# Will this change to a Trainium2 kernel pass its check?

The kernel runs 4 model parts in a row (lintf, samvit, mingru, tinystar) on the 8 cores of one Trainium2 chip. It is written with Tile and Bass and kept as a source tree under src/, which a build step joins into one file. The check builds it, runs it in the instruction-level simulator with the race detector on, and compares the outputs with a reference. The source before the change passes.

## The change

~~~diff
--- a/src/lintf/mlp.py
+++ b/src/lintf/mlp.py
@@ -27,6 +27,7 @@
     p.act.engine.preload_act_table(FN.Gelu_apprx_tanh)
     spin(p, 4, 6)
     h2 = norm(p, x1)
+    p.stream.through("s.own", after=h2[0])
     hid = up_gelu(p, t("l.hid"), t("l.h2T"), t("l.up"), t("l.cols"), C.BIAS_UP, (0, 1, 2, 3), h2, [p.stream.mark("l.up0", "l.up1", "l.up2", "l.up3")] * 4)
     steps = [(t("l.hid")[:, j, :], t("l.down")[:, j, :], hid[j], p.stream.mark(f"l.down{j // 8}")) for j in range(16)]
     m = chain(p, bank.ap, [bias_row(p, t("l.rows"), C.ROW_DOWN, ALL, 128)] + steps, bank.free, part="next")
--- a/src/mingru/mlp.py
+++ b/src/mingru/mlp.py
@@ -22,6 +22,7 @@
     xn = p.dve.after(m).scalar_tensor_tensor(t("m.xn2"), residual(p), root[:rows, :], t("m.gm"), ALU.mult, ALU.mult)
     (m,) = turn(p, t("m.xn2"), (0,), (FOUR,), xn)
     h2 = p.dve.after(m).tensor_copy(t("m.h2T"), bf16(p.bank[0])[:, 0 : 4 * rows].rearrange("p (k r) -> p k r", k=4))
+    p.stream.through("t.wv", after=h2)
     hid = []
     for c, (gb, ub) in enumerate(RING):
         for b, w in ((gb, t("m.gate")), (ub, t("m.up"))):
--- a/src/samvit/attend.py
+++ b/src/samvit/attend.py
@@ -47,6 +47,7 @@
     v = chain(p, vb.ap[:, 0:384], rows_by(t("s.hT"), t("s.wv"), slice(0, 384)) + [bias_row(p, t("s.rows"), C.ROW_V, slice(0, 384), 128)])
     v = p.dve.after(v).tensor_copy(t("s.v"), vb.ap[:, 0:384].rearrange("p (h f) -> p h f", h=6))
     vb.free = v
+    p.stream.through("t.kn", after=q)
     return [q, k], v
 def stage(p, side):
     return project(p, norm(p, side))
--- a/src/samvit/mlp.py
+++ b/src/samvit/mlp.py
@@ -44,6 +44,7 @@
     x1 = projected(p, heads)
     spin(p, 4, 6)
     h2, xh = norm(p, x1)
+    p.stream.through("m.wo", after=h2[0])
     hid = up_gelu(p, t("s.hid"), t("s.h2T"), t("s.up"), t("s.cols"), C.BIAS_UP, (0, 1, 6, 7), h2, [p.stream.mark("s.up0", "s.up1", "s.up2")] * 3)
     for c, out in enumerate(halves(p, PARTIAL)):
         steps = [bias_row(p, t("s.half"), C.ROW_DOWN, C.COLS[c], 128)]
--- a/src/schedule.py
+++ b/src/schedule.py
@@ -45,18 +45,18 @@
             nc.gpsimd.remote_dma_hostgen_rebase()
             k, mine = l_attend.stage(p)
             states = exchange.gather(p, "states", t("l.states"), t("l.mine").rearrange("p j f -> p (j f)"), mine)
-            p.stream.through("s.own", after=states.here)
+            p.stream.through("l.down1", after=states.here)
             y = l_mlp.stage(p, l_mix.stage(p, k, states))
             warm.spin(p, 0, 10)
             rows = exchange.swap(p, "rows", t("l.pair")[:, 0, :], t("l.pair")[:, 1, :], y)
-            p.stream.through("t.kn", after=rows.here)
+            p.stream.through("s.up2", after=rows.here)
         with p.section("samvit"):
             s_attend.prepare(p)
             qk, v = s_attend.stage(p, side)
             m_windows.prepare(p)
             mT = s_scores.stage(p, qk, v)
             heads = exchange.swap(p, "heads", t("s.other"), t("s.mT").rearrange("p j r -> p (j r)"), mT)
-            p.stream.through("m.wo", after=heads.here)
+            p.stream.through("s.down1", after=heads.here)
             s_mlp.early(p, mT)
             part = s_mlp.stage(p, heads)
             halves = exchange.scatter(p, "halves", t("s.halves"), t("s.part"), part, "R (m S j) c -> S (R m j) c", m=4, j=4)
@@ -67,29 +67,31 @@
             piece, y1 = m_windows.stage(p, None)
             pieces = exchange.gather(p, "pieces", t("m.pieces"), t("m.piece").rearrange("p k r -> p (k r)"), piece)
             p.stream.through("m.up", after=pieces.here)
-            exchange.to_first(p, "outs", [(p.gathered["y0"], t("l.pair")[:, 1, :]), (p.gathered["y1"], t("m.y1"))], y1)
             warm.spin(p, 1, 9)
             g = m_scan.stage(p, pieces)
             trail = exchange.scatter(p, "trail", t("m.gT"), t("m.g"), g)
-            p.stream.through("t.down", after=trail.here)
+            p.stream.through("m.down", after=trail.here)
             m_mlp.early(p)
             warm.spin(p, 1, 6)
             m_mlp.stage(p, trail)
+            exchange.to_first(p, "outs", [(p.gathered["y0"], t("l.pair")[:, 1, :]), (p.gathered["y1"], t("m.y1"))], y1)
         with p.section("tinystar"):
             t_query.prepare(p)
+            p.stream.through("t.vn")
             q, kv = t_query.stage(p)
+            exchange.gather(p, "y2", p.gathered["y2"], t("m.y2"), None)
             mT = t_attend.stage(p, q, *kv)
             h2 = t_mlp.project(p, mT)
             h2s = exchange.gather(p, "h2s", t("t.h2s"), t("t.h2T").rearrange("p k r -> p (k r)"), h2)
+            warm.spin(p, 6, 8)
             p.stream.hold(h2s.here)
         with tc.If(core == 0):
             outputs.by_rank(p, p.outs[0], p.gathered["y0"])
             outputs.by_fours(p, p.outs[1], p.gathered["y1"], 0, 16, 0)
+            outputs.by_fours(p, p.outs[2], p.gathered["y2"], 7, 3, 0)
+            outputs.by_fours(p, p.outs[2], p.gathered["y2"], 0, 7, 3)
         with p.section("tinystar_mlp"):
             shares = exchange.scatter(p, "shares", t("t.shares"), t("t.part"), t_mlp.stage(p, h2s), "R p (S c) -> S p R c")
-            exchange.gather(p, "y2", p.gathered["y2"], t("m.y2"), None)
             exchange.gather(p, "all", t("t.all"), t("t.y"), t_total.stage(p, shares))
-        outputs.by_fours(p, p.outs[2], p.gathered["y2"], 7, 3, 0)
-        outputs.by_fours(p, p.outs[2], p.gathered["y2"], 0, 7, 3)
         nc.scalar.dma_start(out=p.outs[3], in_=t("t.all").rearrange("p s c -> p (s c)"))
 
--- a/src/tinystar/query.py
+++ b/src/tinystar/query.py
@@ -33,6 +33,7 @@
     m, src = turned(p, t("t.xn")[:, 0:512], REPEATED, 0, xn)
     hT = affine(p, t("t.hT"), src, C.TILES_A, C.GAIN_A, C.BIAS_A, [m, p.cols_t])
     p.bank[0].free = hT
+    p.stream.through("t.down", after=hT)
     q, qb = None, p.bank[1]
     for j in range(6):
         q = chain(p, qb.ap[:, j * B : j * B + B], cols_by(t("t.hT"), t("t.wq"), slice(j * 128, j * 128 + 128)), hT)
--- a/src/tinystar/total.py
+++ b/src/tinystar/total.py
@@ -1,6 +1,8 @@
-from src.common.isa import ALU, X
+from src.common.mm import chain
+from src.tinystar import config as C
 def stage(p, shares):
-    t = p.t
-    m = p.dve.after(shares.there).tensor_reduce(t("t.sum"), t("t.shares").rearrange("p r c -> p c r"), X, ALU.add)
-    return p.dve.after(m).tensor_copy(t("t.y"), t("t.sum"))
+    t, n, bank = p.t, C.TOTAL, p.bank[0]
+    out = bank.ap[:n, 0:n]
+    m = chain(p, out, [(t("ident")[:n, :n], t("t.shares")[:, r, :]) for r in range(8)], [shares.there, bank.free])
+    return p.dve.after(m).tensor_copy(t("t.y"), out)
 
~~~

## Review

The diff moves many calls of p.stream.through, adds one without the argument after ("t.vn" in src/schedule.py) and adds one with after=hT in src/tinystar/query.py. Starting from that name: where is through defined, and which calls of the stream, its marks and holds exist in the whole of src/ before the change?

~~~text
$ grep -rnE 'stream\b|def (through|hold|mark)' src
src/tinystar/query.py:61:    return k, p.stream.move(t("t.vn")[64:65, :, 5, :], t("t.vnew"), v)
src/tinystar/mlp.py:12:        x1 = chain(p, out, rows_by(t("t.mT"), t("t.wo"), C.COLS[c]), [mT, p.stream.mark("t.wo")], part="next")
src/tinystar/mlp.py:25:    hid = up_gelu(p, t("t.hid"), x, t("t.up"), t("t.cols"), C.BIAS_UP, (0, 1, 2), h2s.there, [p.stream.mark("t.up")] * 3, per_bank=1)
src/tinystar/mlp.py:28:        steps = [(t("t.sel"), t("t.x1")[:, C.COLS[c]]), bias_row(p, t("t.eighth"), C.ROW_DOWN, C.COLS[c], C.TOTAL)] + [(t("t.hid")[:, j, :], t("t.down")[:, j, C.COLS[c]], hid[j], p.stream.mark("t.down")) for j in range(3)]
src/tinystar/loads.py:3:from src.common.stream import Batch
src/samvit/mlp.py:23:        x1 = chain(p, out, [(other[:, k, :], t("s.far")[:, k, C.COLS[c]]) for k in range(3)], [heads.there, p.stream.mark("s.far")], part="next")
src/samvit/mlp.py:47:    hid = up_gelu(p, t("s.hid"), t("s.h2T"), t("s.up"), t("s.cols"), C.BIAS_UP, (0, 1, 6, 7), h2, [p.stream.mark("s.up0", "s.up1", "s.up2")] * 3)
src/samvit/mlp.py:50:        steps += [(t("s.hid")[:, j, :], t("s.down")[:, j, C.COLS[c]], hid[j], p.stream.mark(f"s.down{j // 6}")) for j in range(12)]
src/samvit/loads.py:2:from src.common.stream import Batch
src/schedule.py:32:        p.stream.add(batches)
src/schedule.py:37:        p.stream.add(l_loads.batches(p))
src/schedule.py:41:            p.stream.through("l.up0")
src/schedule.py:48:            p.stream.through("s.own", after=states.here)
src/schedule.py:52:            p.stream.through("t.kn", after=rows.here)
src/schedule.py:59:            p.stream.through("m.wo", after=heads.here)
src/schedule.py:63:            p.stream.through("m.gate", after=halves.here)
src/schedule.py:69:            p.stream.through("m.up", after=pieces.here)
src/schedule.py:74:            p.stream.through("t.down", after=trail.here)
src/schedule.py:84:            p.stream.hold(h2s.here)
src/common/stream.py:16:    def through(self, name, after=None):
src/common/stream.py:23:    def hold(self, mark):
src/common/stream.py:43:    def mark(self, *names):
src/common/program.py:4:from src.common.stream import Stream
src/common/program.py:20:        self.stream = Stream(self)
src/common/program.py:33:            self.stream.begin()
src/common/program.py:36:            self.stream.finish(done)
src/mingru/mlp.py:18:    x1 = chain(p, residual(p), rows_by(t("m.gT"), t("m.wo"), ALL), [trail.there, p.stream.mark("m.wo")], part="next")
src/mingru/mlp.py:30:                m = chain(p, p.bank[b].ap[:, n * rows : n * rows + rows], [(w[:, k, j * 128 : j * 128 + 128], t("m.h2T")[:, k, :]) for k in range(4)], [h2, p.stream.mark("m.gate", "m.up"), p.bank[b].free])
src/mingru/mlp.py:35:    steps = [(t("m.hid")[:, j, :], t("m.down")[:, j, :], hid[j // 4], p.stream.mark("m.down")) for j in range(12)]
src/mingru/loads.py:1:from src.common.stream import Batch
src/mingru/scan.py:15:    mf, mu, my = chain(p, f, over(t("m.wf")), [pieces.there, p.stream.mark("m.wf", "m.wu", "m.wy"), [p.bank[b].free for b in (4, 5, 6)]]), chain(p, u, over(t("m.wu"))), chain(p, y, over(t("m.wy")))
src/lintf/mix.py:15:        m = chain(p, bank.ap[:, s], steps, p.stream.mark("l.wq"))
src/lintf/mix.py:51:    return chain(p, p.bank[RESIDUAL].ap, rows_by(p.t("l.mT"), p.t("l.wo"), ALL), [mT, p.stream.mark("l.wo")], part="next")
src/lintf/mlp.py:30:    hid = up_gelu(p, t("l.hid"), t("l.h2T"), t("l.up"), t("l.cols"), C.BIAS_UP, (0, 1, 2, 3), h2, [p.stream.mark("l.up0", "l.up1", "l.up2", "l.up3")] * 4)
src/lintf/mlp.py:31:    steps = [(t("l.hid")[:, j, :], t("l.down")[:, j, :], hid[j], p.stream.mark(f"l.down{j // 8}")) for j in range(16)]
src/lintf/loads.py:1:from src.common.stream import Batch
src/lintf/attend.py:11:    root = statistics(p, t("l.x"), [ALL], t("stat"), t("mean"), t("root")[:, 0:1], C.EPS, p.stream.mark("l.x"))
src/lintf/attend.py:13:    ready = columns(p, cols, [(t("l.wide"), FOUR), (t("l.tall"), [ALL_128])], 7, p.stream.mark("l.vec"), p.act)
src/lintf/attend.py:28:    biases = [p.ident_ready, p.stream.mark("l.rows")]
src/lintf/attend.py:31:    k = chain(p, kb.ap, rows_by(t("l.hT"), t("l.wk"), ALL) + [bias_row(p, rows, C.ROW_K, ALL, 128)], [hT, biases, p.stream.mark("l.wk")])
(41 lines in all)
~~~

The grep points to src/common/stream.py lines 16, 23 and 43 for through, hold and mark, and to src/tinystar/query.py line 61 for a use of move. From that file: in what order are the batches issued, which queue and semaphore does each take, and what do hold, move and mark guarantee when batches are issued earlier?

~~~text
$ cat -n src/common/stream.py | sed -n '1,60p'
1	from src.common.lanes import Mark
2	RING = 24
3	class Batch:
4	    def __init__(self, name, loads, queue="sync"):
5	        self.name, self.loads, self.queue = name, loads, queue
6	class Stream:
7	    def __init__(self, program):
8	        self.nc = program.nc
9	        self.ring = [program.tc.alloc_semaphore(f"load{i}") for i in range(RING)]
10	        self.order, self.issued = [], 0
11	        self.begin()
12	    def begin(self):
13	        self.count, self.live, self.done = [0] * RING, {}, []
14	    def add(self, batches):
15	        self.order += batches
16	    def through(self, name, after=None):
17	        self.hold(after)
18	        while True:
19	            batch = self.order.pop(0)
20	            self.issue(batch)
21	            if batch.name == name:
22	                return
23	    def hold(self, mark):
24	        if mark is not None:
25	            self.nc.sync.wait_ge(mark.sem, mark.count)
26	    def issue(self, batch):
27	        slot = self.issued % RING
28	        self.issued += 1
29	        engine = getattr(self.nc, batch.queue)
30	        if self.count[slot]:
31	            engine.wait_ge(self.ring[slot], self.count[slot])
32	        for dst, src in batch.loads:
33	            engine.dma_start(out=dst, in_=src).then_inc(self.ring[slot], 16)
34	        self.count[slot] += 16 * len(batch.loads)
35	        mark = self.live[batch.name] = Mark(self.ring[slot], self.count[slot])
36	        self.done += [(mark, dst) for dst, _ in batch.loads]
37	        return mark
38	    def move(self, dst, src, ready):
39	        self.nc.scalar.wait_ge(ready.sem, ready.count)
40	        mark = self.issue(Batch("move", [(dst, src)], "scalar"))
41	        self.done.append((mark, src))
42	        return mark
43	    def mark(self, *names):
44	        return [self.live.get(n) for n in names]
45	    def finish(self, done):
46	        for mark, ap in self.done:
47	            t = ap.tensor
48	            done.setdefault((mark.sem, mark.count), []).append(t[tuple(slice(None) for _ in t.shape)])
~~~

The grep points to src/schedule.py lines 32 to 84, where the diff moves most of its calls. From that file: in what order do the sections, the exchanges and the batch lists stand before the change?

~~~text
$ cat -n src/schedule.py | sed -n '1,80p'
1	from contextlib import ExitStack
2	from src.common import consts, exchange, outputs, slots, warm
3	from src.common.program import Program
4	from src.lintf import attend as l_attend
5	from src.lintf import loads as l_loads
6	from src.lintf import mix as l_mix
7	from src.lintf import mlp as l_mlp
8	from src.lintf import plan as l_plan
9	from src.mingru import loads as m_loads
10	from src.mingru import mlp as m_mlp
11	from src.mingru import plan as m_plan
12	from src.mingru import scan as m_scan
13	from src.mingru import windows as m_windows
14	from src.samvit import attend as s_attend
15	from src.samvit import loads as s_loads
16	from src.samvit import mlp as s_mlp
17	from src.samvit import plan as s_plan
18	from src.samvit import scores as s_scores
19	from src.tinystar import attend as t_attend
20	from src.tinystar import keys as t_keys
21	from src.tinystar import loads as t_loads
22	from src.tinystar import mlp as t_mlp
23	from src.tinystar import plan as t_plan
24	from src.tinystar import query as t_query
25	from src.tinystar import total as t_total
26	PLAN = [*consts.PLAN, *slots.PLAN, *l_plan.PLAN, *s_plan.PLAN, *m_plan.PLAN, *t_plan.PLAN]
27	def fill(p, core):
28	    first, second = s_loads.batches(p, core)
29	    m_own, m_late = m_loads.batches(p)
30	    vec, kn, vn, t_first, t_late = t_loads.batches(p, core)
31	    for batches in (first, [kn], second, m_own, m_late, [vec], t_first, [vn], t_late):
32	        p.stream.add(batches)
33	def run(tc, ins, outs):
34	    with ExitStack() as stack, tc.manual_schedule():
35	        p = Program(tc, ins, outs, PLAN, stack)
36	        t, nc = p.t, p.nc
37	        p.stream.add(l_loads.batches(p))
38	        side = nc.vector.snap(nc.vector.partition_id() // 4)
39	        p.gathered = slots.gathered(p)
40	        with p.section("lintf"):
41	            p.stream.through("l.up0")
42	            core = nc.sync.partition_id()
43	            fill(p, core)
44	            consts.make(p)
45	            nc.gpsimd.remote_dma_hostgen_rebase()
46	            k, mine = l_attend.stage(p)
47	            states = exchange.gather(p, "states", t("l.states"), t("l.mine").rearrange("p j f -> p (j f)"), mine)
48	            p.stream.through("s.own", after=states.here)
49	            y = l_mlp.stage(p, l_mix.stage(p, k, states))
50	            warm.spin(p, 0, 10)
51	            rows = exchange.swap(p, "rows", t("l.pair")[:, 0, :], t("l.pair")[:, 1, :], y)
52	            p.stream.through("t.kn", after=rows.here)
53	        with p.section("samvit"):
54	            s_attend.prepare(p)
55	            qk, v = s_attend.stage(p, side)
56	            m_windows.prepare(p)
57	            mT = s_scores.stage(p, qk, v)
58	            heads = exchange.swap(p, "heads", t("s.other"), t("s.mT").rearrange("p j r -> p (j r)"), mT)
59	            p.stream.through("m.wo", after=heads.here)
60	            s_mlp.early(p, mT)
61	            part = s_mlp.stage(p, heads)
62	            halves = exchange.scatter(p, "halves", t("s.halves"), t("s.part"), part, "R (m S j) c -> S (R m j) c", m=4, j=4)
63	            p.stream.through("m.gate", after=halves.here)
64	        with p.section("mingru"):
65	            m_scan.prepare(p)
66	            t_keys.turn(p, range(0, 12), (4, 5, 6, 7), t_keys.double(p))
67	            piece, y1 = m_windows.stage(p, None)
68	            pieces = exchange.gather(p, "pieces", t("m.pieces"), t("m.piece").rearrange("p k r -> p (k r)"), piece)
69	            p.stream.through("m.up", after=pieces.here)
70	            exchange.to_first(p, "outs", [(p.gathered["y0"], t("l.pair")[:, 1, :]), (p.gathered["y1"], t("m.y1"))], y1)
71	            warm.spin(p, 1, 9)
72	            g = m_scan.stage(p, pieces)
73	            trail = exchange.scatter(p, "trail", t("m.gT"), t("m.g"), g)
74	            p.stream.through("t.down", after=trail.here)
75	            m_mlp.early(p)
76	            warm.spin(p, 1, 6)
77	            m_mlp.stage(p, trail)
78	        with p.section("tinystar"):
79	            t_query.prepare(p)
80	            q, kv = t_query.stage(p)
~~~

The stream file showed that issue takes ring slots in turn, waits on the engine of the batch's own queue, and that move writes from the scalar queue with no wait on an earlier load of its destination. The schedule file showed through("t.down") in mingru, at line 74. From src/tinystar/query.py: which loaded tiles are read with no mark, and does the move into t.vn wait for the t.vn load?

~~~text
$ cat -n src/tinystar/query.py | sed -n '1,62p'
1	from src.common.isa import ALU, FN
2	from src.common.mm import bias_col, bias_row, chain, cols_by, rows_by
3	from src.common.norm import centred, statistics
4	from src.common.turn import bf16
5	from src.common.vectors import JOINED, REPEATED, SIX, columns
6	from src.tinystar import config as C
7	B = C.SEQS
8	def prepare(p):
9	    t, pool = p.t, p.pool
10	    parts = [(t("t.wide"), JOINED), (t("t.wide"), SIX), (t("t.tall"), [slice(0, 128)])]
11	    p.cols_t = columns(p, t("t.cols"), parts, 7, None, p.act)
12	    pool.tensor_copy(t("t.swap")[:, 0:64], t("ident")[:, 64:128])
13	    pool.tensor_copy(t("t.swap")[:, 64:128], t("ident")[:, 0:64])
14	    pool.tensor_copy(t("t.sel"), t("t.pick"))
15	    p.act.engine.preload_act_table(FN.Exp)
16	    p.zeros = [pool.memset(t("t.qq"), 0.0), pool.memset(t("t.pr")[:, :, 1, 320:384], 0.0)]
17	def affine(p, out, src, tiles, gain, bias, mark):
18	    four = p.t("t.cols")[:, tiles : tiles + 24].rearrange("p (k v) -> p k v", v=4)
19	    column = lambda v: four[:, :, v : v + 1].to_broadcast([128, 6, B])
20	    m = p.dve.after(mark).tensor_tensor(p.t("t.hf"), src, column(gain), ALU.mult)
21	    return p.dve.after(m).tensor_tensor(out, p.t("t.hf"), column(bias), ALU.add)
22	def turned(p, xn, tiles, bank, mark):
23	    dst = bf16(p.bank[bank])[:, 0 : 6 * B]
24	    for n, s in enumerate(tiles):
25	        lane = p.pe.after(mark, p.bank[bank].free)
26	        m = (lane if n == 5 else lane.quiet).transpose(dst[:, n * B : n * B + B], xn[:, s], p.t("ident")[:B, :B])
27	    return m, dst.rearrange("p (k r) -> p k r", k=6)
28	def stage(p):
29	    t, cols = p.t, p.t("t.cols")
30	    x = t("m.y2")[:B, :]
31	    root = statistics(p, x, C.CHUNKS, t("stat"), t("mean"), t("root")[:, 0:1], C.EPS, None)
32	    xn = centred(p, t("t.xn")[:, 0:512], x, t("mean"), t("root")[:, 0:1], root)
33	    m, src = turned(p, t("t.xn")[:, 0:512], REPEATED, 0, xn)
34	    hT = affine(p, t("t.hT"), src, C.TILES_A, C.GAIN_A, C.BIAS_A, [m, p.cols_t])
35	    p.bank[0].free = hT
36	    q, qb = None, p.bank[1]
37	    for j in range(6):
38	        q = chain(p, qb.ap[:, j * B : j * B + B], cols_by(t("t.hT"), t("t.wq"), slice(j * 128, j * 128 + 128)), hT)
39	    out = qb.ap[:, 0 : 6 * B].rearrange("p (k r) -> p k r", k=6)
40	    bias = cols[:, C.BIAS_Q : C.BIAS_Q + 6].rearrange("p (k a) -> p k a", a=1).to_broadcast([128, 6, B])
41	    q = p.dve.after(q).tensor_tensor(t("t.hf"), out, bias, ALU.add)
42	    q = p.dve.after(q).tensor_scalar(t("t.qT"), t("t.hf"), C.SCALE, None, ALU.mult)
43	    s = chain(p, p.bank[0].ap[:, 0 : 6 * B], [(t("t.swap"), t("t.qT").rearrange("p k r -> p (k r)"))], [q, p.bank[0].free])
44	    swapped = p.bank[0].ap[:, 0 : 6 * B].rearrange("p (k r) -> p k r", k=6)
45	    marks = []
46	    for lo, even, odd in ((0, t("t.qT"), swapped), (64, swapped, t("t.qT"))):
47	        for first, src in ((0, even), (6, odd)):
48	            dst, part = t("t.qq")[lo : lo + 64, :, first : first + 6], src[lo : lo + 64, :, :].rearrange("p k r -> p r k")
49	            marks.append(p.act.after(s, p.zeros).copy(dst, part) if src is swapped else p.dve.after(s, p.zeros).tensor_copy(dst, part))
50	    p.bank[0].free = marks
51	    return marks, new_entries(p, hT)
52	def new_entries(p, hT):
53	    t, rows = p.t, p.t("t.rows")
54	    kb, vb = p.bank[2], p.bank[3]
55	    wk = t("t.wk").rearrange("p k a e -> p k (a e)")
56	    k = chain(p, kb.ap[:, 0:B], cols_by(t("t.hT"), wk, slice(0, 128)) + [bias_col(p, rows, C.ROW_K, slice(0, 128), B)], hT)
57	    v = chain(p, vb.ap[:B, 0:64], rows_by(t("t.hT"), t("t.wv"), slice(0, 64)) + [bias_row(p, rows, C.ROW_V, slice(0, 64), B)])
58	    k = p.act.after(k).copy(t("t.kT")[64:128, :, 2, 64], kb.ap[64:128, 0:B])
59	    v = p.act.after(v).copy(t("t.vnew"), vb.ap[:B, 0:64])
60	    kb.free = vb.free = v
61	    return k, p.stream.move(t("t.vn")[64:65, :, 5, :], t("t.vnew"), v)
~~~

Lines 31 to 57 of src/tinystar/query.py read t.wq, t.wk, t.wv and t.rows with no mark of their loads, and line 61 moves into t.vn[64:65, :, 5, :] waiting on v, not on a t.vn load. The grep named src/tinystar/loads.py as a user of Batch. Which names, slices and queues do its lists vec, kn, vn, first and late hold, and does t.vn's load cover row 64 of block 5?

~~~text
$ cat -n src/tinystar/loads.py | sed -n '1,60p'
1	import numpy as np
2	from concourse import bass
3	from src.common.stream import Batch
4	from src.common.vectors import tall_loads, tiled, wide_loads
5	from src.tinystar import config as C
6	def cache(p, core, name, tile):
7	    src = p.ins[f"tinystar_{name}_past"].rearrange("(m s j) o n e -> m s j (o n) e", m=3, s=8)
8	    loads = []
9	    for m in range(3):
10	        mine = src[m, bass.ds(core, 1), :, :, :].rearrange("s j n e -> (s j) n e")
11	        rows = slice(4 * m, 4 * m + 4)
12	        for part, first, deep in ((tile[0:64, rows, :, :], 0, 6), (tile[64:128, rows, 0:5, :], 384, 5)):
13	            keys = mine[:, first : first + 64 * deep, :].rearrange("j (p t) e -> p j t e", t=deep)
14	            loads.append((part, keys))
15	    return loads
16	def selection():
17	    out = np.zeros((8, 12, 96), np.float32)
18	    for r in range(8):
19	        for i in range(12):
20	            out[r, i, 32 * (i // 4) + 4 * r + i % 4] = 1
21	    return out
22	def batches(p, core):
23	    i, t = (lambda n: p.ins["tinystar_" + n]), p.t
24	    split = lambda tile, src: list(zip((tile[:, 0:4], tile[:, 4:6]), tiled(i(src), joined=True)))
25	    plain = lambda name, src: Batch("t." + name, [(t("t." + name), i(src).rearrange("(k p) n -> p k n", p=128))])
26	    row = lambda n: i(n).rearrange("(a n) -> a n", a=1)
27	    table = p.nc.inline_tensor(selection(), name="row_selection")
28	    own = [
29	        Batch("t.vec", wide_loads([i(n) for n in C.WIDE], t("t.wide")) + tall_loads([i(n) for n in C.TALL], t("t.tall")) + [
30	            (t("t.rows")[0:1, :], row("b_o")),
31	            (t("t.rows")[1:2, :], row("b_down")),
32	            (t("t.rows")[2:3, 0:64], row("b_k")),
33	            (t("t.rows")[2:3, 64:128], row("b_k")),
34	            (t("t.rows")[3:4, 0:64], row("b_v")),
35	            (t("t.pick"), table[bass.ds(core, 1), :, :].rearrange("a i n -> (a i) n")),
36	        ]),
37	        Batch("t.kn", cache(p, core, "k", t("t.kn"))),
38	        Batch("t.vn", cache(p, core, "v", t("t.vn"))),
39	    ]
40	    wk = [pair for a in range(2) for pair in split(t("t.wk")[:, :, a, :], "w_k")]
41	    first = [Batch("t.wq", split(t("t.wq"), "w_q")), Batch("t.wk", wk), Batch("t.wv", split(t("t.wv"), "w_v"))]
42	    return *own, first, [plain("wo", "w_o"), Batch("t.up", [(t("t.up"), tiled(i("w_up")))]), plain("down", "w_down")]
~~~

Line 61 of src/tinystar/query.py returns k and the mark of the move into t.vn as a pair. The schedule, before and after the change, takes that pair as kv and unpacks it into t_attend.stage, from src/tinystar/attend.py. Which parts of t.vn does that file read, and is the read held by anything other than the mark of the move?

~~~text
$ cat -n src/tinystar/attend.py | sed -n '1,60p'
1	from src.common.isa import ALU, FN, X, XY
2	from src.common.turn import bf16
3	from src.common.warm import spin
4	from src.tinystar import config as C
5	from src.tinystar.residual import early
6	SIZES = (384, 321)
7	MIX = 2
8	def scores(p, g, q, k):
9	    t, pair = p.t, p.pairs[1 + g]
10	    for s in range(C.PER_GROUP):
11	        b, out = C.PER_GROUP * g + s, slice(C.PAD * s, C.PAD * s + C.PAD)
12	        for half in range(2):
13	            lo = 64 * half
14	            lane = p.pe.after(q, k, p.bank[2 + 2 * g].free, p.bank[3 + 2 * g].free)
15	            last = s == 3 and half == 1
16	            m = (lane if last else lane.quiet).matmul(pair[out, half, 0:384], t("t.qq")[lo : lo + 64, b, :], t("t.kT")[lo : lo + 64, b, :, :].rearrange("p i n -> p (i n)"), start=True, stop=True)
17	    return m
18	def highest(p, g, m):
19	    return p.dve.after(m).tensor_reduce(p.t("t.top")[:, g : g + 1], p.pairs[1 + g][:, :, 0:384], XY, ALU.max, negate=True)
20	def raised(p, g, top):
21	    t, pair = p.t, p.pairs[1 + g]
22	    for half, n in enumerate(SIZES):
23	        m = p.act.after(top, p.zeros).activation(t("t.pr")[:, g, half, 0:n], pair[:, half, 0:n], FN.Exp, bias=t("t.top")[:, g : g + 1], accum_out=t("t.tot")[:, g, half : half + 1])
24	    p.bank[2 + 2 * g].free = p.bank[3 + 2 * g].free = m
25	    return m
26	def weights(p, g, m):
27	    t, bank = p.t, p.bank[g % 2]
28	    dst = bf16(bank)[:, 0:768].rearrange("p (j r) -> p j r", j=6)
29	    for j in range(6):
30	        lane = p.pe.after(m, bank.free)
31	        a = (j // 2) * 128
32	        k = (lane if j == 5 else lane.quiet).transpose(dst[:, j, :], t("t.pr")[:, g, j % 2, a : a + 128], t("ident"))
33	    bank.free = p.dve.after(k).tensor_copy(t("t.prT")[:, g, :, :], dst)
34	    return bank.free
35	def values(p, g, m, v):
36	    t, out = p.t, p.bank[MIX].ap[:, 64 * g : 64 * g + 64]
37	    for j in range(6):
38	        n = 128 if j < 5 else 65
39	        for s in range(C.PER_GROUP):
40	            b, rows = C.PER_GROUP * g + s, slice(C.PAD * s, C.PAD * s + C.PAD)
41	            lane = p.pe.after(m, v if j == 5 else None, p.bank[MIX].free)
42	            last = j == 5 and s == 3
43	            r = (lane if last else lane.quiet).matmul(out[rows, :], t("t.prT")[:n, g, j, rows], t("t.vn")[:n, b, j, :], start=j == 0, stop=j == 5)
44	    return r
45	def collected(p, m, inv):
46	    t, bank = p.t, p.bank[0]
47	    src = p.bank[MIX].ap[:, 0:192].rearrange("p (g e) -> p g e", g=3)
48	    d = p.dve.after(m, inv).tensor_tensor(t("t.mix"), src, t("t.inv").rearrange("p (g a) -> p g a", a=1).to_broadcast([128, 3, 64]), ALU.mult)
49	    p.bank[MIX].free = d
50	    dst = bf16(bank)[0:64, 0:384]
51	    for g in range(C.GROUPS):
52	        lane = p.pe.after(d, bank.free)
53	        k = (lane if g == 2 else lane.quiet).transpose(dst[:, 128 * g : 128 * g + 128], t("t.mix")[:, g, :], t("ident"))
54	    by_seq = dst.rearrange("p (b r) -> p b r", r=C.PAD)
55	    for par in range(2):
56	        d = p.dve.after(k).tensor_copy(t("t.mT")[64 * par : 64 * par + 64, :, :].rearrange("p j b -> p b j"), by_seq[:, :, 6 * par : 6 * par + 6])
57	    bank.free = d
58	    return d
59	def stage(p, q, k, v):
60	    groups = range(C.GROUPS)
~~~

The stream file showed begin clearing its counts and live marks, and the first grep showed src/common/program.py lines 33 and 36 calling begin and finish. What does a section boundary in src/common/program.py wait for, and do loads issued in one section complete before the next?

~~~text
$ cat -n src/common/program.py | sed -n '1,70p'
1	from contextlib import contextmanager
2	from src.common.arena import Arena
3	from src.common.lanes import EPOCH, Lane
4	from src.common.stream import Stream
5	class Bank:
6	    def __init__(self, ap):
7	        self.ap, self.free = ap, None
8	class Program:
9	    def __init__(self, tc, ins, outs, plan, stack):
10	        self.tc, self.nc = tc, tc.nc
11	        nc = tc.nc
12	        self.ins = {k: v[tuple(slice(None) for _ in v.shape)] for k, v in ins.items()}
13	        self.outs = [v[:, :] for v in outs]
14	        engines = dict(pe=nc.tensor, act=nc.scalar, dve=nc.vector, pool=nc.gpsimd)
15	        self.lanes = {k: Lane(k, e, tc.alloc_semaphore("lane_" + k)) for k, e in engines.items()}
16	        self.pe, self.act, self.dve, self.pool = (self.lanes[k] for k in engines)
17	        self.arena = Arena(tc, plan, stack)
18	        self.pairs = self.arena.pairs
19	        self.bank = [Bank(self.pairs[i // 2][:, i % 2, :]) for i in range(8)]
20	        self.stream = Stream(self)
21	        self.entered = False
22	    def t(self, name):
23	        return self.arena.ap(name)
24	    @contextmanager
25	    def section(self, name):
26	        done = {}
27	        EPOCH[0] += 1
28	        with self.tc.tile_critical(name=name, done=done):
29	            for lane in self.lanes.values():
30	                lane.begin()
31	            for bank in self.bank:
32	                bank.free = None
33	            self.stream.begin()
34	            self.finished, self.foreign = {}, []
35	            yield
36	            self.stream.finish(done)
37	            for sem, count, ap in self.foreign:
38	                done.setdefault((sem, count), []).append(whole(ap))
39	            for lane in self.lanes.values():
40	                assert lane.covered, f"{name}: the last instructions of {lane.name} raise nothing"
41	                if lane.count:
42	                    late = [whole(a) for n, a in lane.touched.items() if n not in self.finished]
43	                    done.setdefault((lane.sem, lane.count), []).extend(late)
44	            for tensor, mark in self.finished.values():
45	                done.setdefault((mark.sem, mark.count), []).append(tensor)
46	    def finish(self, ap, mark):
47	        self.finished[ap.tensor.name] = (whole(ap), mark)
48	def whole(ap):
49	    t = ap.tensor
50	    return t[tuple(slice(None) for _ in t.shape)]
~~~

Line 43 of src/tinystar/attend.py reads t.vn; for j below 5, line 41 passes m and the free mark of the bank, without v. src/common/program.py wraps each section in tile_critical, and Program takes Arena from src/common/arena.py. Hazards: t.vn or late t tiles loaded in their reading section; tiles loaded earlier over memory still held; through names popped out of order; y2, outs and output order; t.shares dtype in the new matmul. How does the arena place and release tiles?

~~~text
$ cat -n src/common/arena.py | sed -n '1,70p'
1	from concourse import mybir
2	from src.common.isa import BF16, F32
3	STAGES = ("l_attend", "l_mlp", "s_attend", "s_mlp", "m_scan", "m_gates", "m_mlp", "t_attend", "t_mlp", "t_sum")
4	SIZES = {
5	    "const": 18176,
6	    "w1": 49152,
7	    "w2": 61440,
8	    "w3": 11264,
9	    "w4": 27648,
10	    "recv": 17408,
11	    "act": 22528,
12	}
13	START = {}
14	for _name, _size in SIZES.items():
15	    START[_name] = sum(SIZES[k] for k in START)
16	TOTAL = sum(SIZES.values())
17	WIDTH = {BF16: 2, F32: 4}
18	def pack(region, start, span, items):
19	    out, at = [], start
20	    for name, shape, dtype in items:
21	        free = WIDTH[dtype]
22	        for n in shape[1:]:
23	            free *= n
24	        out.append((name, START[region] + at, free, shape, dtype, (STAGES.index(span[0]), STAGES.index(span[1]))))
25	        at += (free + 31) // 32 * 32
26	    assert at <= SIZES[region], f"{region}: {at} bytes packed, {SIZES[region]} in the region"
27	    return out
28	def check(plan):
29	    assert len({p[0] for p in plan}) == len(plan), "two tensors of one name"
30	    for i, (a, at, n, _, _, span) in enumerate(plan):
31	        for b, bt, m, _, _, other in plan[:i]:
32	            if at < bt + m and bt < at + n and span[0] <= other[1] and other[0] <= span[1]:
33	                raise AssertionError(f"{a} and {b} share bytes in one stage")
34	class Arena:
35	    def __init__(self, tc, plan, stack):
36	        check(plan)
37	        nc = self.nc = tc.nc
38	        base = (nc.sbuf_base + 63) // 64 * 64
39	        pad = base - nc.sbuf_base
40	        stack.enter_context(nc.sbuf_tensor("arena", [128, TOTAL + pad], mybir.dt.uint8))
41	        self.plan = {p[0]: p for p in plan}
42	        self.base, self.placed = base, {}
43	        self.pairs = [stack.enter_context(nc.psum_tensor(f"pair{i}", [128, 2, 512], F32)) for i in range(4)]
44	    def ap(self, name):
45	        if name not in self.placed:
46	            _, at, _, shape, dtype, _ = self.plan[name]
47	            self.placed[name] = self.nc.alloc_sbuf_tensor_at(name, list(shape), dtype, offset=self.base + at)
48	        t = self.placed[name]
49	        return t[tuple(slice(None) for _ in shape_of(t))]
50	def shape_of(t):
51	    return t.shape
~~~

The schedule file imports PLAN from consts, slots and the four plan files, and src/common/arena.py consumes it. Which names stand next to the tiles of the diff (t.vn, t.kn, s.up, s.down, t.y), and with which dtype?

~~~text
$ grep -rnE '"(t\.vn|t\.kn|t\.vnew|t\.shares|t\.y|t\.sum|ident|s\.up|s\.down|s\.own|s\.far|m\.wo|m\.down|m\.y2|l\.down|l\.up|t\.down|t\.up|t\.wo)|Batch\(f?"s\.|return first|y2' src
src/tinystar/query.py:12:    pool.tensor_copy(t("t.swap")[:, 0:64], t("ident")[:, 64:128])
src/tinystar/query.py:13:    pool.tensor_copy(t("t.swap")[:, 64:128], t("ident")[:, 0:64])
src/tinystar/query.py:26:        m = (lane if n == 5 else lane.quiet).transpose(dst[:, n * B : n * B + B], xn[:, s], p.t("ident")[:B, :B])
src/tinystar/query.py:30:    x = t("m.y2")[:B, :]
src/tinystar/query.py:59:    v = p.act.after(v).copy(t("t.vnew"), vb.ap[:B, 0:64])
src/tinystar/query.py:61:    return k, p.stream.move(t("t.vn")[64:65, :, 5, :], t("t.vnew"), v)
src/tinystar/total.py:4:    m = p.dve.after(shares.there).tensor_reduce(t("t.sum"), t("t.shares").rearrange("p r c -> p c r"), X, ALU.add)
src/tinystar/total.py:5:    return p.dve.after(m).tensor_copy(t("t.y"), t("t.sum"))
src/tinystar/mlp.py:12:        x1 = chain(p, out, rows_by(t("t.mT"), t("t.wo"), C.COLS[c]), [mT, p.stream.mark("t.wo")], part="next")
src/tinystar/mlp.py:25:    hid = up_gelu(p, t("t.hid"), x, t("t.up"), t("t.cols"), C.BIAS_UP, (0, 1, 2), h2s.there, [p.stream.mark("t.up")] * 3, per_bank=1)
src/tinystar/mlp.py:28:        steps = [(t("t.sel"), t("t.x1")[:, C.COLS[c]]), bias_row(p, t("t.eighth"), C.ROW_DOWN, C.COLS[c], C.TOTAL)] + [(t("t.hid")[:, j, :], t("t.down")[:, j, C.COLS[c]], hid[j], p.stream.mark("t.down")) for j in range(3)]
src/tinystar/plan.py:16:        ("t.kn", (128, 12, 6, 64), BF16),
src/tinystar/plan.py:17:        ("t.vn", (128, 12, 6, 64), BF16),
src/tinystar/plan.py:26:        ("t.wo", (128, 6, 768), BF16),
src/tinystar/plan.py:27:        ("t.up", (128, 6, 384), BF16),
src/tinystar/plan.py:28:        ("t.down", (128, 3, 768), BF16),
src/tinystar/plan.py:36:        ("t.vnew", (12, 64), BF16),
src/tinystar/plan.py:52:        ("t.y", (96, 96), BF16),
src/tinystar/plan.py:53:        ("t.sum", (96, 96), F32),
src/tinystar/loads.py:37:        Batch("t.kn", cache(p, core, "k", t("t.kn"))),
src/tinystar/loads.py:38:        Batch("t.vn", cache(p, core, "v", t("t.vn"))),
src/tinystar/loads.py:42:    return *own, first, [plain("wo", "w_o"), Batch("t.up", [(t("t.up"), tiled(i("w_up")))]), plain("down", "w_down")]
src/tinystar/attend.py:32:        k = (lane if j == 5 else lane.quiet).transpose(dst[:, j, :], t("t.pr")[:, g, j % 2, a : a + 128], t("ident"))
src/tinystar/attend.py:43:            r = (lane if last else lane.quiet).matmul(out[rows, :], t("t.prT")[:n, g, j, rows], t("t.vn")[:n, b, j, :], start=j == 0, stop=j == 5)
src/tinystar/attend.py:53:        k = (lane if g == 2 else lane.quiet).transpose(dst[:, 128 * g : 128 * g + 128], t("t.mix")[:, g, :], t("ident"))
src/tinystar/residual.py:10:        steps = [(t("ident")[:B, :B], t("m.y2")[:B, C.CHUNKS[c]]), bias_row(p, t("t.rows"), C.ROW_O, C.COLS[c], B)]
src/tinystar/keys.py:9:            src = t("t.kn")[:, b, 2 * i : 2 * i + 2, :].rearrange("p j e -> p (j e)")
src/tinystar/keys.py:10:            m = (lane if i == 2 else lane.quiet).transpose(dst[:, i * 128 : i * 128 + 128], src, t("ident"))
src/tinystar/keys.py:15:    return p.dve.tensor_copy(t("t.kn")[64:128, :, 5, :], t("t.kn")[0:64, :, 5, :])
src/samvit/mlp.py:16:        steps = [(t("ident"), x[:, C.CHUNKS[c]]), bias_row(p, t("s.rows"), C.ROW_O, cols, 128)]
src/samvit/mlp.py:17:        steps += [(t("s.mT")[:, k, :], t("s.own")[:, k, cols], mT) for k in range(3)]
src/samvit/mlp.py:23:        x1 = chain(p, out, [(other[:, k, :], t("s.far")[:, k, C.COLS[c]]) for k in range(3)], [heads.there, p.stream.mark("s.far")], part="next")
src/samvit/mlp.py:47:    hid = up_gelu(p, t("s.hid"), t("s.h2T"), t("s.up"), t("s.cols"), C.BIAS_UP, (0, 1, 6, 7), h2, [p.stream.mark("s.up0", "s.up1", "s.up2")] * 3)
src/samvit/mlp.py:50:        steps += [(t("s.hid")[:, j, :], t("s.down")[:, j, C.COLS[c]], hid[j], p.stream.mark(f"s.down{j // 6}")) for j in range(12)]
src/samvit/plan.py:16:        ("s.own", (128, 3, 768), BF16),
src/samvit/plan.py:17:        ("s.far", (128, 3, 768), BF16),
src/samvit/plan.py:18:        ("s.up", (128, 6, 1536), BF16),
src/samvit/plan.py:19:        ("s.down", (128, 12, 768), BF16),
src/samvit/scores.py:31:        m = (lane if j == 2 else lane.quiet).transpose(dst[:, j, :], t("s.pr")[:, par, j, :], t("ident"))
src/samvit/loads.py:7:    w = lambda name, src: Batch("s." + name, list(zip((t("s." + name)[:, 0:4, :], t("s." + name)[:, 4:6, :]), tiled(i(src), joined=True))))
(82 lines in all)
~~~

In src/schedule.py the exchange calls carry the marks here and there, and the diff moves gather y2 with no mark and to_first. From src/common/exchange.py: which engine and semaphores does a gather or to_first use, and does any of their waits stand behind the completion of a t.vn load?

~~~text
$ cat -n src/common/exchange.py | sed -n '1,80p'
1	from concourse.libnrt import CoreAddress, get_dma_mask_from_physical, logical_to_physical_core_id
2	from concourse.replica_groups import get_cc_xor_peer_info
3	from src.common.isa import GROUP
4	from src.common.lanes import Mark
5	CORES_PER_NODE = 128
6	TO_FIRST = 4 * 16 + 4 * 8
7	class Sent:
8	    def __init__(self, here, there):
9	        self.here, self.there = here, there
10	def _semaphores(p, name):
11	    return [p.tc.alloc_semaphore(f"{name}_{end}", fresh=True) for end in ("in", "out")]
12	def _track(p, arrived, n, dst, sent, m, src):
13	    p.foreign += [(arrived, n, dst), (sent, m, src)]
14	    return Sent(Mark(sent, m), Mark(arrived, n))
15	def flat(marks):
16	    if isinstance(marks, (list, tuple)):
17	        return [m for part in marks for m in flat(part)]
18	    return [] if marks is None else [marks]
19	def _broadcast(p, name, dst, src, ready, **how):
20	    arrived, sent = _semaphores(p, name)
21	    pool, last = p.nc.gpsimd, flat(ready)
22	    p.pool.after(last[:-1])
23	    if not p.entered:
24	        how["bir_kernel_barrier"], p.entered = GROUP, True
25	    trigger = pool.remote_dma_broadcast_einops(dst, src, remote_sem=arrived, local_sem=sent, **how)
26	    if last:
27	        trigger.wait_op(last[-1].sem, last[-1].count, "sem-ge")
28	    return _track(p, arrived, trigger.ins.remote_sem_inc(), dst, sent, pool.remote_dma_broadcast_local_sem_inc, src)
29	def gather(p, name, every, mine, ready):
30	    return _broadcast(p, name, every, mine, ready, repeat="R p f -> S p R f")
31	def scatter(p, name, out, mine, ready, pattern="R p S f -> S p R f", **sizes):
32	    return _broadcast(p, name, out, mine, ready, rearrange=pattern, sizes=sizes or None)
33	def swap(p, name, theirs, mine, ready):
34	    arrived, sent = _semaphores(p, name)
35	    pool = p.nc.gpsimd
36	    for arm in pool.switch_core_id(n=CORES_PER_NODE):
37	        peer = get_cc_xor_peer_info(arm.logical, 4)
38	        pool.wait_ge(ready.sem, ready.count)
39	        pool.remote_dma(theirs, mine, remote_sem=arrived, local_sem=sent, pid=peer.peer_pid, routing_id=peer.peer_routing_id, dma_engine_mask=peer.peer_dma_mask)
40	    n = bin(peer.peer_dma_mask).count("1")
41	    return _track(p, arrived, n, theirs, sent, n, mine)
42	def to_first(p, name, pieces, ready):
43	    arrived, sent = _semaphores(p, name)
44	    pool = p.nc.gpsimd
45	    for arm in pool.switch_core_id(n=CORES_PER_NODE):
46	        rank = arm.logical % 8
47	        here, there = (logical_to_physical_core_id(k) for k in (arm.logical, arm.logical - rank))
48	        first, mask = CoreAddress.from_physical(there), get_dma_mask_from_physical(here, there)
49	        for m in flat(ready):
50	            pool.wait_ge(m.sem, m.count)
51	        for gathered, mine in pieces:
52	            pool.remote_dma(gathered[:, rank, :], mine, remote_sem=arrived, local_sem=sent, pid=first.pnc, routing_id=first.rid, dma_engine_mask=mask)
53	        own = len(pieces) * bin(mask).count("1")
54	        if rank:
55	            pool.nop().then_inc(arrived, len(pieces) * TO_FIRST)
56	        if own < len(pieces) * 16:
57	            pool.nop().then_inc(sent, len(pieces) * 16 - own)
58	    for gathered, mine in pieces:
59	        p.foreign += [(arrived, len(pieces) * TO_FIRST, gathered), (sent, len(pieces) * 16, mine)]
~~~

Line 35 of src/tinystar/attend.py takes v, while line 59 opens stage, whose body was cut by the range. From its remaining lines: what marks does stage pass to values as m and v, and does any name a t.vn load?

~~~text
$ cat -n src/tinystar/attend.py | sed -n '59,90p'
59	def stage(p, q, k, v):
60	    groups = range(C.GROUPS)
61	    raw = [scores(p, g, q, k) for g in groups]
62	    spin(p, 0, 4)
63	    tops = [highest(p, g, raw[g]) for g in groups]
64	    marks = [raised(p, g, tops[g]) for g in groups]
65	    by_keys = [weights(p, 0, marks[0])]
66	    for g in groups:
67	        if g < 2:
68	            by_keys.append(weights(p, g + 1, marks[g + 1]))
69	        else:
70	            early(p)
71	        m = values(p, g, by_keys[g], v)
72	    d = p.dve.after(marks[-1]).tensor_reduce(p.t("t.inv"), p.t("t.tot"), X, ALU.add)
73	    return collected(p, m, p.dve.after(d).reciprocal(p.t("t.inv"), p.t("t.inv")))
~~~

The arena fixes offsets by region and checks shared bytes by stage; exchange waits run on gpsimd for the ready marks passed in, not for t.vn, and the fresh semaphores count arrivals and sends. Lines 59 to 73 of src/tinystar/attend.py pass weights marks and the move as m and v. The grep did not show samvit's lists, dtypes of t.shares and ident, or regions. From samvit's Batch names: is s.up2 ahead of t.kn?

~~~text
$ grep -rnE 'w\("|for n in .*up|range\(.*up|"s\.(up|down)|"(t\.shares|ident|m\.down|l\.down|m\.wo)", \(|second|first = |first,|return \[|pack\("|TOTAL = 9|Batch\(f|\*pack' src
src/main.py:5:    for n in ("w_q", "w_k", "w_v", "w_up"):
src/main.py:7:    for n in ("b_q", "b_k", "b_v", "b_up"):
src/tinystar/query.py:47:        for first, src in ((0, even), (6, odd)):
src/tinystar/config.py:4:TOTAL = 96
src/tinystar/plan.py:5:    *pack("const", 12192, (FIRST, S), [
src/tinystar/plan.py:15:    *pack("w4", 0, (FIRST, A), [
src/tinystar/plan.py:20:    *pack("w1", 36864, ("s_attend", A), [
src/tinystar/plan.py:25:    *pack("w2", 20480, ("m_scan", S), [
src/tinystar/plan.py:30:    *pack("act", 2048, (A, S), [
src/tinystar/plan.py:46:    *pack("w2", 0, (A, S), [
src/tinystar/plan.py:50:    *pack("w2", 9216, (M, S), [
src/tinystar/loads.py:12:        for part, first, deep in ((tile[0:64, rows, :, :], 0, 6), (tile[64:128, rows, 0:5, :], 384, 5)):
src/tinystar/loads.py:30:            (t("t.rows")[0:1, :], row("b_o")),
src/tinystar/loads.py:31:            (t("t.rows")[1:2, :], row("b_down")),
src/tinystar/loads.py:32:            (t("t.rows")[2:3, 0:64], row("b_k")),
src/tinystar/loads.py:33:            (t("t.rows")[2:3, 64:128], row("b_k")),
src/tinystar/loads.py:34:            (t("t.rows")[3:4, 0:64], row("b_v")),
src/tinystar/loads.py:41:    first = [Batch("t.wq", split(t("t.wq"), "w_q")), Batch("t.wk", wk), Batch("t.wv", split(t("t.wv"), "w_v"))]
src/tinystar/loads.py:42:    return *own, first, [plain("wo", "w_o"), Batch("t.up", [(t("t.up"), tiled(i("w_up")))]), plain("down", "w_down")]
src/tinystar/residual.py:6:    return [p.pairs[PAIR][:rows, 0, :], p.pairs[PAIR][:rows, 1, 0:256]]
src/samvit/mlp.py:11:    return [p.pairs[pair][:, 0, :], p.pairs[pair][:, 1, 0:256]]
src/samvit/mlp.py:47:    hid = up_gelu(p, t("s.hid"), t("s.h2T"), t("s.up"), t("s.cols"), C.BIAS_UP, (0, 1, 6, 7), h2, [p.stream.mark("s.up0", "s.up1", "s.up2")] * 3)
src/samvit/mlp.py:50:        steps += [(t("s.hid")[:, j, :], t("s.down")[:, j, C.COLS[c]], hid[j], p.stream.mark(f"s.down{j // 6}")) for j in range(12)]
src/samvit/plan.py:5:    *pack("const", 3456, (FIRST, M), [
src/samvit/plan.py:12:    *pack("w2", 0, (FIRST, M), [
src/samvit/plan.py:18:        ("s.up", (128, 6, 1536), BF16),
src/samvit/plan.py:19:        ("s.down", (128, 12, 768), BF16),
src/samvit/plan.py:22:    *pack("act", 0, (A, M), [
src/samvit/plan.py:27:    *pack("act", 4096, (A, M), [
src/samvit/plan.py:37:    *pack("act", 11392, (A, M), [
src/samvit/loads.py:12:    first = [
src/samvit/loads.py:16:        w("wq", "w_q"),
src/samvit/loads.py:17:        w("wk", "w_k"),
src/samvit/loads.py:18:        w("wv", "w_v"),
src/samvit/loads.py:21:        *[Batch(f"s.up{c}", [(t("s.up")[:, 2 * c : 2 * c + 2, :], up[:, 2 * c : 2 * c + 2, :])]) for c in range(3)],
src/samvit/loads.py:23:    return first, [
src/samvit/loads.py:24:        *[Batch(f"s.down{c}", [(t("s.down")[:, 6 * c : 6 * c + 6, :], down[:, 6 * c : 6 * c + 6, :])]) for c in range(2)],
src/samvit/attend.py:50:    return [q, k], v
src/schedule.py:28:    first, second = s_loads.batches(p, core)
src/schedule.py:30:    vec, kn, vn, t_first, t_late = t_loads.batches(p, core)
(88 lines in all)
~~~

The grep put s.up0 to s.up2 in samvit's first list (lines 12 to 21) and s.down0 and s.down1 in the second, so s.up2 stands ahead of t.kn. It did not show the dtypes of t.shares and ident, nor every region, so these stay open. Does the missing wait on the t.vn load show up as a data race?

## Verdict

1. The change issues loads at other points. src/schedule.py lines 31 and 32 order t_first, vn, t_late. The new through("t.wv") in mingru stops before vn, so t.vn is now issued in tinystar by through("t.vn").
2. Before, through("t.down") in mingru (line 74) issued t.vn there. src/common/program.py line 36 hands its mark to done at the section's end, likely what ordered tinystar's reads.
3. Now, src/tinystar/attend.py line 41 makes the PE wait on m, and on v for j == 5. Lines 59 to 73 pass weights' marks as m; v is the mark of the move (src/tinystar/query.py line 61). Line 43 reads t.vn with no load mark.
4. The move waits on vnew's mark, then on its own ring slot if that has a count (src/common/stream.py lines 26 to 42). It takes another slot than vn: vn, wo, up, down and the move are five consecutive issues in a ring of 24. Its row 64 of block 5 is disjoint from the load (loads.py line 12).
5. Weighs most: the t.vn DMA writes and the PE reads are unordered, a race even if the load likely finishes first.
6. Pop order closes: s.up2 is in first, ahead of t.kn. src/tinystar/mlp.py lines 12, 25 and 28 call p.stream.mark for t.wo, t.up and t.down.
7. Open, weighed lower: dtypes in the new total matmul, effects of moving outs, y2 and the outputs, and bytes under earlier loads.

Forecast: data race.

## The check

~~~text
tile_stack_lintf_samvit_mingru_tinystar.py: 45 modules, 1487 lines
E   concourse.bass_interp.WorkerRaceCondition: Worker process crashed during simulation: 1 (exit code 1), 2 (exit code 1), 3 (exit code 1), 4 (exit code 1), 5 (exit code 1), 6 (exit code 1), 7 (exit code 1), 8 (exit code 1)
E   Worker 1 raised bass_rust.RaceCondition: Single-core race (core 0)
E   READ(timed_kernel/t.vn_155) without proper synchronization with prior op WRITE(timed_kernel/t.vn_155) that updates load15 to 32, but this READ only waited on load15 >= 16. The prior op is SDMA packets on HWDGE queue of SP (qSPDynamicHW) engines 0,1,2,3,4,5,6,7,8,9,10,11,12,13,14,15 (#73 on engine 0).
E   Prior Instruction I-2895 :  SP DMACopy wait:S[load15]>=16 out=[dt.bfloat16@timed_kernel/t.vn_155_set:[[4608, 64], [384, 4], [1, 384]], R64[SP_bcreg0_lo:SP_bcreg0_hi]] in=[dt.bfloat16@tinystar_v_past_set:R[SP_tmp_3760][[384, 64], [45056, 4], [1, 384]], R64[SP_bcreg0_lo:SP_bcreg0_hi]] queue=qSPDynamicHW mode=Copy oob_is_err=True cce_op=AluOpType.bypass single_packet=False ant_dge_precooked=False  update:S[load15]+=16 layer=timed_kernel
E   Current Instruction I-3075 :  PE Matmult wait:S[lane_dve]>=96 out=[dt.float32@pair1_set:[[1024, 32], [1, 64]]] in=[dt.bfloat16@timed_kernel/t.vn_155_set:[[4608, 128], [1, 64]], dt.bfloat16@timed_kernel/t.prT_3063_set:[[2304, 128], [1, 32]]] start_tensor_calc=True stop_tensor_calc=False tile_size=(128, 32) tile_position=(0, 0)  layer=timed_kernel
E   Prior WRITE AP: PhysicalAccessPattern(ap=[[4608, 64], [384, 4], [1, 384]], offset=0, dtype=dt.bfloat16, dynamic_ap_info=None, memref='timed_kernel/t.vn_155', memsetref='timed_kernel/t.vn_155_set', shape_register=None, bass_ap=None)
E   Current READ AP: PhysicalAccessPattern(ap=[[4608, 128], [1, 64]], offset=0, dtype=dt.bfloat16, dynamic_ap_info=None, memref='timed_kernel/t.vn_155', memsetref='timed_kernel/t.vn_155_set', shape_register=None, bass_ap=None)
E   Shadow view of prior WRITE:1186
E   Shadow view of current READ:1301
E   Prior Instruction Traceback:
E     File "test_sim_stack_lintf_samvit_mingru_tinystar.py", line 1161, in test_tile_stack_lintf_samvit_mingru_tinystar
E       _rtest()
E     File "test_sim_stack_lintf_samvit_mingru_tinystar.py", line 867, in test_tile_stack_lintf_samvit_mingru_tinystar
E       _ret = tile_stack_lintf_samvit_mingru_tinystar_kernel(tc, ins, outs)
E     File "src/main.py:16, in tile_stack_lintf_samvit_mingru_tinystar_kernel
E       schedule__run(tc, ins, outs)
E     File "src/schedule.py:80, in schedule__run
E       p.stream.through("t.vn")
E     File "src/common/stream.py:20, in through
E       self.issue(batch)
E     File "src/common/stream.py:33, in issue
E       engine.dma_start(out=dst, in_=src).then_inc(self.ring[slot], 16)
E   Current Instruction Traceback:
E     File "test_sim_stack_lintf_samvit_mingru_tinystar.py", line 1161, in test_tile_stack_lintf_samvit_mingru_tinystar
E       _rtest()
E     File "test_sim_stack_lintf_samvit_mingru_tinystar.py", line 867, in test_tile_stack_lintf_samvit_mingru_tinystar
E       _ret = tile_stack_lintf_samvit_mingru_tinystar_kernel(tc, ins, outs)
E     File "src/main.py:16, in tile_stack_lintf_samvit_mingru_tinystar_kernel
E       schedule__run(tc, ins, outs)
E     File "src/schedule.py:83, in schedule__run
E       mT = tinystar_attend__stage(p, q, *kv)
E     File "src/tinystar/attend.py:71, in tinystar_attend__stage
E       m = tinystar_attend__values(p, g, by_keys[g], v)
E     File "src/tinystar/attend.py:43, in tinystar_attend__values
E       r = (lane if last else lane.quiet).matmul(out[rows, :], t("t.prT")[:n, g, j, rows], t("t.vn")[:n, b, j, :], start=j == 0, stop=j == 5)
E     File "src/common/lanes.py:9, in <lambda>
E       return lambda *args, **how: self.lane.issue(op, False, args, how)
E     File "src/common/lanes.py:30, in issue
E       inst = getattr(self.engine, op)(*args, **how)
E   caused by RuntimeError: in instruction I-3075: OpDebugInfo(OpDebugInfoData { op_name: None, tensorizer_id: None, filename: Some("tile_stack_lintf_samvit_mingru_tinystar.py"), lineno: Some(94), bass_funcname: Some("common_lanes__Lane.issue"), kernel_name: Some("test_tile_stack_lintf_samvit_mingru_tinystar:timed_kernel"), 
E   (The other workers' errors are in this exception's `raised`, and on stderr.)
1 failed
~~~

## Finding the cause

The run answered yes: a RaceCondition on t.vn, where the PE Matmult of src/tinystar/attend.py line 43 prints a wait on lane_dve >= 96 and counts for the detector as ordered after load15 >= 16 only, while the first t.vn DMA raises load15 to 32. The traceback names src/common/lanes.py lines 9 and 30. Does Lane.after take the list that mark returns, and does the lane drop or keep repeated waits?

~~~text
$ cat -n src/common/lanes.py | sed -n '1,80p'
1	EPOCH = [0]
2	class Mark:
3	    def __init__(self, sem, count):
4	        self.sem, self.count, self.epoch = sem, count, EPOCH[0]
5	class Quiet:
6	    def __init__(self, lane):
7	        self.lane = lane
8	    def __getattr__(self, op):
9	        return lambda *args, **how: self.lane.issue(op, False, args, how)
10	class Lane:
11	    def __init__(self, name, engine, sem):
12	        self.name, self.engine, self.sem = name, engine, sem
13	        self.quiet = Quiet(self)
14	        self.begin()
15	    def begin(self):
16	        self.count, self.covered, self.seen, self.touched = 0, True, {}, {}
17	    def after(self, *marks):
18	        for m in marks:
19	            if isinstance(m, (list, tuple)):
20	                self.after(*m)
21	            elif m is not None and m.epoch == EPOCH[0] and self.seen.get(id(m.sem), 0) < m.count:
22	                self.engine.wait_ge(m.sem, m.count)
23	                self.seen[id(m.sem)] = m.count
24	        return self
25	    def issue(self, op, marked, args, how):
26	        for a in (*args, *how.values()):
27	            tensor = getattr(a, "tensor", None)
28	            if tensor is not None and tensor.name not in self.touched:
29	                self.touched[tensor.name] = a
30	        inst = getattr(self.engine, op)(*args, **how)
31	        self.covered = marked
32	        if not marked:
33	            return None
34	        inst.then_inc(self.sem, 1)
35	        self.count += 1
36	        return Mark(self.sem, self.count)
37	    def __getattr__(self, op):
38	        return lambda *args, **how: self.issue(op, True, args, how)
~~~

The race also leaves the open question of the dtypes in the new matmul of src/tinystar/total.py. The plan lines of the earlier search were cut at forty. Starting from the names t.shares and ident: with which shape and dtype do PLAN entries place them?

~~~text
$ grep -rnE '"(t\.shares|ident|t\.h2s|m\.y2)", *\(' src
src/common/slots.py:10:    ("t.h2s", (128, 8, 72), BF16),
src/common/slots.py:11:    ("t.shares", (96, 8, 96), BF16),
src/common/consts.py:5:    ("ident", (128, 128), BF16),
src/mingru/plan.py:45:        ("m.y2", (40, 512), BF16),
~~~

The output printed the race for worker 1, core 0, and lists all eight workers as crashed. Starting from the race text in check.log: which tensors do its race lines name, t.vn or others as well?

~~~text
$ grep -rnE 'without proper synchronization|raised bass_rust' check.log
542:E   Worker 1 raised bass_rust.RaceCondition: Single-core race (core 0)
543:E   READ(timed_kernel/t.vn_155) without proper synchronization with prior op WRITE(timed_kernel/t.vn_155) that updates load15 to 32, but this READ only waited on load15 >= 16. The prior op is SDMA packets on HWDGE queue of SP (qSPDynamicHW) engines 0,1,2,3,4,5,6,7,8,9,10,11,12,13,14,15 (#73 on engine 0).
~~~

The lane file answers yes: after takes nested lists, skips marks of another epoch and waits once per count (lines 17 to 24); t.shares and ident are both BF16. The race texts found in check.log all name t.vn. The question of the patch: does a wait of the PE on the mark of the t.vn batch, at the first matmul of values, cure the race?

The detector names a PE READ of t.vn (src/tinystar/attend.py line 43) against a t.vn DMA on the SP queue that raises load15 to 32, with load15 >= 16 the most the READ waited on. The added p.stream.through("t.vn") in src/schedule.py line 80 issues that batch inside tinystar, after the change stopped mingru's loads at t.wv. Previously through("t.down") issued it in mingru. Line 41 of attend.py makes the PE wait for m, the weights' DVE mark, and for v, the move's mark, when j == 5; neither follows the six loads of the batch (src/tinystar/loads.py lines 9 to 14). The batch's own mark, held in Stream.live, is waited on by no line of values.

~~~diff
--- a/src/tinystar/attend.py
+++ b/src/tinystar/attend.py
@@ -38,7 +38,7 @@
         n = 128 if j < 5 else 65
         for s in range(C.PER_GROUP):
             b, rows = C.PER_GROUP * g + s, slice(C.PAD * s, C.PAD * s + C.PAD)
-            lane = p.pe.after(m, v if j == 5 else None, p.bank[MIX].free)
+            lane = p.pe.after(m, p.stream.mark("t.vn"), v if j == 5 else None, p.bank[MIX].free)
             last = j == 5 and s == 3
             r = (lane if last else lane.quiet).matmul(out[rows, :], t("t.prT")[:n, g, j, rows], t("t.vn")[:n, b, j, :], start=j == 0, stop=j == 5)
     return r
~~~

The race on t.vn should go away, because the PE then waits for all six loads before its first t.vn read. The batch was issued in the same section, so its mark has the current epoch. The check likely passes; a second fault behind the race remains possible, likely in the moved exchanges.

~~~text
tile_stack_lintf_samvit_mingru_tinystar.py: 45 modules, 1487 lines
Relative error of output 0 in the simulator: 2.730e-03
Relative error of output 1 in the simulator: 4.127e-03
Relative error of output 2 in the simulator: 5.113e-03
Relative error of output 3 in the simulator: 6.109e-03
1 passed
~~~

## Why

The change stops mingru's loads at t.wv and issues the t.vn batch inside tinystar, through p.stream.through("t.vn") at src/schedule.py line 80. In src/tinystar/attend.py, line 41 made the PE wait for m and, at j == 5, for the move's mark v, but not for the batch's own mark; line 43 then read t.vn. The run ended in RaceCondition: a DMA on the SP queue raises load15 to 32, and the read had waited on load15 only up to 16. Adding p.stream.mark("t.vn") to line 41 was the single edit, and the check passed. In these runs, reads of t.vn without a wait on its load's mark held when the batch was issued in the section before the reads, and failed when it was issued in the same section, where adding the mark held.

Read before the verdict: src/common/stream.py:1-60, src/schedule.py:1-80, src/tinystar/query.py:1-62, src/tinystar/loads.py:1-60, src/tinystar/attend.py:1-60, src/common/program.py:1-70, src/common/arena.py:1-70, src/common/exchange.py:1-80, src/tinystar/attend.py:59-90.
